# Will this change to a Trainium2 kernel pass its check?

The kernel runs 3 model parts in a row (granite350, mixerl, yuan) on the 8 cores of one Trainium2 chip. It is written with Tile and Bass and kept as a source tree under src/, which a build step joins into one file. The check builds it, runs it in the instruction-level simulator with the race detector on, and compares the outputs with a reference. The source before the change passes.

## The change

~~~diff
--- a/src/common/arena.py
+++ b/src/common/arena.py
@@ -2,7 +2,7 @@
 from src.common.isa import BANK, BF, F32, P
 CONSTS = {
     "ident": ((128,), BF), "mask": ((128,), BF), "mask_t": ((2, 128), BF), "ones": ((128,), F32), "neg": ((128,), F32),
-    "onesb": ((128,), BF), "negb": ((128,), BF), "half": ((8,), F32), "rows": ((128,), BF), "cols": ((36,), F32),
+    "onesb": ((128,), BF), "negb": ((128,), BF), "half": ((8,), F32), "rows": ((128,), BF), "cols": ((60,), F32),
 }
 GRANITE_W = {"g_wo": ((8, 128), BF), "g_wgu": ((8, 512), BF), "g_wd": ((2, 1024), BF)}
 MIXER_W = {"m_wtu": ((3, 512), BF), "m_wtd": ((4, 384), BF), "m_wup": ((8, 512), BF), "m_wdn": ((4, 1024), BF), "m_vec": ((5, 128), BF)}
@@ -17,7 +17,7 @@
     "g_nm": ((2,), BF), "g_p": ((8, 2, 128), BF), "g_rs": ((2,), F32), "g_mixn": ((128,), BF),
 }
 GRANITE_FFN = {
-    "g_xs": ((8, 128), BF), "g_mix": ((8, 128), BF), "g_mixg": ((3, 8, 128), BF), "g_x1n": ((8, 128), F32), "g_x1b": ((128,), BF),
+    "g_xs": ((8, 128), BF), "g_mix": ((8, 128), BF), "g_mixg": ((3, 8, 128), BF), "g_x1n": ((8, 128), F32), "g_x1b": ((2, 128), BF),
     "g_junk1": ((8, 128), BF), "g_x1": ((8, 65), F32), "g_x1g": ((3, 8, 65), F32), "g_hr": ((8,), F32), "g_cc": ((8,), F32),
     "g_th": ((256,), F32), "g_tmp": ((256,), F32), "g_hid": ((256,), BF), "g_hidt": ((2, 128), BF),
 }
--- a/src/common/columns.py
+++ b/src/common/columns.py
@@ -1,13 +1,15 @@
 from src.common.isa import BF
-ROWS = {"g_a": 0, "g_m": 8, "b_tu": 9, "b_td": 13, "b_up": 16, "y_g": 20}
-COUNT = 36
-def turn(k, bank, at):
+ROWS = {"g_a": 0, "g_m": 32, "b_tu": 33, "b_td": 37, "b_up": 40, "y_g": 44}
+GROUPS = [(0, 8), (32, 60)]
+COUNT = 60
+def turn(k, g, bank, at):
     nc, m = k.nc, k.t
     pe, act, dve, pool = at
-    turned = bank[:].bitcast(BF)[:, 0:COUNT]
-    nc.tensor.transpose(turned, m.rows[0:COUNT, :], m.ident[0:COUNT, 0:COUNT]).then_inc(k.pe, 1)
+    a, b = GROUPS[g]
+    turned = bank[:].bitcast(BF)[:, 0 : b - a]
+    nc.tensor.transpose(turned, m.rows[a:b, :], m.ident[a:b, a:b]).then_inc(k.pe, 1)
     nc.vector.wait_ge(k.pe, pe + 1)
-    nc.vector.tensor_copy(m.cols[:], turned).then_inc(k.dve, 1)
+    nc.vector.tensor_copy(m.cols[:, a:b], turned).then_inc(k.dve, 1)
     return pe + 1, act, dve + 1, pool
 def col(k, name, i=0):
     return k.t.cols[:, ROWS[name] + i : ROWS[name] + i + 1]
--- a/src/common/parts.py
+++ b/src/common/parts.py
@@ -1,6 +1,7 @@
 from src.common import exchange, pe as group
 from src.common.isa import P
 SLOTS, PIECES = 3, 15
+GRANITE, MIXER, YUAN = (0, 1, 2, 3, 4, 8, 9, 10), (5, 6, 7), (11, 12, 13, 14)
 def spread(k, q, at, banks, left):
     nc, s = k.nc, q % SLOTS
     pe, act, dve, pool = at
--- a/src/granite350/ffn.py
+++ b/src/granite350/ffn.py
@@ -44,7 +44,7 @@
     for half, b in enumerate(banks):
         nc.tensor.wait_ge(*left["bank", b])
         group.product(nc, k.banks[b][:], [(m.g_hidt[:, j], m.g_wd[:, j, half * 512 : half * 512 + 512]) for j in range(2)]).then_inc(k.pe, 1)
-    at = parts.spread(k, t, (pe + 2, act, dve, pool), banks, left)
+    at = parts.spread(k, parts.GRANITE[t], (pe + 2, act, dve, pool), banks, left)
     if t + SLOTS < TILES:
         nc.gpsimd.wait_ge(*left["x1 read", t])
         exchange.credit(k, k.x1_ok[s])
--- a/src/granite350/finish.py
+++ b/src/granite350/finish.py
@@ -4,13 +4,13 @@
 from src.granite350.config import RESIDUAL
 def add(k, t, at, left):
     nc, m = k.nc, k.t
-    pe, act, dve, pool = parts.collect(k, t, at, GATE[0], left)
+    pe, act, dve, pool = parts.collect(k, parts.GRANITE[t], at, GATE[0], left)
     nc.vector.wait_ge(k.pe, pe)
     nc.vector.scalar_tensor_tensor(out=m.g_y[:, t], in0=k.banks[GATE[0]][:, 0:P], scalar=RESIDUAL, in1=m.g_x1n[:, t], op0=A.mult, op1=A.add).then_inc(k.dve, 1)
     left["y0", t] = left["bank", GATE[0]] = (k.dve, dve + 1)
     nc.gpsimd.wait_ge(k.dve, dve + 1)
     to, slot, landed = (m.g_yall0, t, k.y0_in[0]) if t < 3 else (m.g_yall1, t - 3, k.y0_in[1])
     exchange.gather(k, to[:, slot], m.g_y[:, t], landed)
-    parts.release(k, t, left)
+    parts.release(k, parts.GRANITE[t], left)
     return pe, act, dve + 1, pool
 
--- a/src/granite350/output.py
+++ b/src/granite350/output.py
@@ -25,7 +25,7 @@
     nc.vector.wait_ge(k.pe, pe + 1)
     nc.vector.scalar_tensor_tensor(out=m.g_x1n[:, t], in0=b, scalar=RESIDUAL, in1=m.g_xs[:, t], op0=A.mult, op1=A.add).then_inc(k.dve, 1)
     nc.vector.wait_ge(k.dve, dve + 1)
-    nc.vector.tensor_copy(m.g_x1b[:], m.g_x1n[:, t]).then_inc(k.dve, 1)
+    nc.vector.tensor_copy(m.g_x1b[:, t % 2], m.g_x1n[:, t]).then_inc(k.dve, 1)
     nc.scalar.wait_ge(k.dve, dve + 1)
     stat = m.g_x1[:, t, 64:65]
     nc.scalar.activation(out=m.g_junk1[:, t], in_=m.g_x1n[:, t], func=F.Square, scale=2.0**-4, accum_out=stat).then_inc(k.act, 1)
@@ -38,7 +38,8 @@
     b = k.banks[GATE[1]][:].bitcast(BF)[:, 0:P]
     nc.tensor.wait_ge(*left["x1", t])
     nc.tensor.wait_ge(*left["bank", GATE[1]])
-    group.turn(nc, b, [m.g_x1b[:]], m.ident).then_inc(k.pe, 1)
+    group.turn(nc, b, [m.g_x1b[:, t % 2]], m.ident).then_inc(k.pe, 1)
+    nc.scalar.wait_ge(*left["columns"])
     nc.scalar.wait_ge(k.pe, pe + 1)
     nc.scalar.activation(out=m.g_x1[:, t, 0:64].bitcast(BF), in_=b, func=F.Copy, scale=columns.col(k, "g_m")).then_inc(k.act, 1)
     left["bank", GATE[1]] = (k.act, act + 1)
--- a/src/granite350/plan.py
+++ b/src/granite350/plan.py
@@ -7,8 +7,9 @@
     "granite350_w_gate": (None, ALL), "granite350_w_up": (None, ALL), "granite350_w_down": (ALL, None), "granite350_g_m": (ALL,),
 }
 FIRST = 0
-LOAD = {"xs": 1, "rows": 2, "wqkv": 3, "rows of others": 7, "cs": 9, "wo": 15, "wgu": 18, "wd": 22}
+LOAD = {"xs": 1, "rows": 2, "wqkv": 3, "cs": 9, "wo": 15, "wgu": 18, "wd": 22}
 X = [0, 6, 8, 16, 17, 20, 21, 23]
+ROWS_OF_OTHERS = [7, 11, 12, 13, 14]
 STATS = [(0, 3), (3, 8)]
 COUNT = 24
 def loads(k):
--- a/src/granite350/prepare.py
+++ b/src/granite350/prepare.py
@@ -2,14 +2,14 @@
 from src.common.arena import PEAKS
 from src.common.isa import A
 from src.common.stream import RING
-from src.granite350.plan import LOAD
+from src.granite350.plan import LOAD, ROWS_OF_OTHERS
 def fold(k, at, left):
     nc, m = k.nc, k.t
     nc.tensor.wait_ge(*left["ident"])
-    for n in (2, 7, 11, 12, 13, 14):
-        nc.tensor.wait_ge(k.ring[n % RING], 16 * (n // RING + 1))
-    pe, act, dve, pool = columns.turn(k, k.banks[PEAKS], at)
-    left["columns"] = left["bank", PEAKS] = (k.dve, dve)
+    n = LOAD["rows"]
+    nc.tensor.wait_ge(k.ring[n % RING], 16 * (n // RING + 1))
+    pe, act, dve, pool = columns.turn(k, 0, k.banks[PEAKS], at)
+    left["bank", PEAKS] = (k.dve, dve)
     for n in range(LOAD["wqkv"], LOAD["wqkv"] + 3):
         nc.vector.wait_ge(k.ring[n % RING], 16 * (n // RING + 1))
     nc.vector.wait_ge(k.dve, dve)
@@ -17,4 +17,12 @@
         nc.vector.tensor_scalar(out=m.g_wqkv[:, c], in0=m.g_wqkv[:, c], scalar1=columns.col(k, "g_a", c), scalar2=None, op0=A.mult).then_inc(k.dve, 1)
     left["w_qkv"] = (k.dve, dve + 8)
     return pe, act, dve + 8, pool
+def others(k, at, left):
+    nc = k.nc
+    for n in ROWS_OF_OTHERS:
+        nc.tensor.wait_ge(k.ring[n % RING], 16 * (n // RING + 1))
+    nc.tensor.wait_ge(*left["bank", PEAKS])
+    at = columns.turn(k, 1, k.banks[PEAKS], at)
+    left["columns"] = left["bank", PEAKS] = (k.dve, at[2])
+    return at
 
--- a/src/mixerl/channels.py
+++ b/src/mixerl/channels.py
@@ -2,7 +2,7 @@
 from src.common.arena import HIDDEN, MIXED_UP
 from src.common.isa import A, BF, F, P
 from src.common.stream import RING
-from src.mixerl.config import FIRST_PIECE, TILES
+from src.mixerl.config import TILES
 from src.mixerl.plan import LOAD
 def hand_out(k, at, left):
     nc, m = k.nc, k.t
@@ -54,5 +54,5 @@
                 nc.tensor.wait_ge(*left["hid", j])
             mm = nc.tensor.matmul(k.banks[b][:], lhsT=m.m_hid[:, j, i * P : i * P + P], rhs=m.m_wdn[:, j, half * 512 : half * 512 + 512], start=j == 0, stop=j == 3)
         mm.then_inc(k.pe, 1)
-    return parts.spread(k, FIRST_PIECE + i, (pe + 2, act, dve, pool), banks, left)
+    return parts.spread(k, parts.MIXER[i], (pe + 2, act, dve, pool), banks, left)
 
--- a/src/mixerl/config.py
+++ b/src/mixerl/config.py
@@ -1,4 +1,3 @@
 TOKENS, TILES = 384, 3
 EPS = 1e-6
-FIRST_PIECE = 8
 
--- a/src/mixerl/finish.py
+++ b/src/mixerl/finish.py
@@ -1,11 +1,10 @@
 from src.common import exchange, parts, pe as group
 from src.common.arena import HIDDEN, MIXED_UP
 from src.common.isa import A, BF, F, P
-from src.mixerl.config import FIRST_PIECE
 def add(k, i, at, left):
     nc, m = k.nc, k.t
     bank = MIXED_UP[i % 2]
-    pe, act, dve, pool = parts.collect(k, FIRST_PIECE + i, at, bank, left)
+    pe, act, dve, pool = parts.collect(k, parts.MIXER[i], at, bank, left)
     nc.vector.wait_ge(*left["x2 + b"])
     nc.vector.wait_ge(k.pe, pe)
     nc.vector.tensor_tensor(out=m.m_y[:, i], in0=k.banks[bank][:, 0:P], in1=m.m_x2[:, i], op=A.add).then_inc(k.dve, 1)
@@ -14,7 +13,7 @@
 def send(k, i, at, left):
     k.nc.gpsimd.wait_ge(*left["y1", i])
     exchange.gather(k, k.t.m_yall[:, i], k.t.m_y[:, i], k.y1_in)
-    parts.release(k, FIRST_PIECE + i, left)
+    parts.release(k, parts.MIXER[i], left)
     return at
 def hand_over(k, i, at, left):
     nc, m = k.nc, k.t
--- /dev/null
+++ b/src/order.py
@@ -0,0 +1,23 @@
+ORDER = [
+    ("squares", 0), ("squares", 1), ("consts",), ("turn", 0), ("prepare",), ("scales", 0), ("turn", 1), ("scales", 1), ("project", 0), ("project", 1),
+    ("others",), ("split", 0), ("split", 1), ("peak", 0, 0), ("turn", 2), ("row", 0), ("turn", 3), ("peak", 1, 0), ("project", 2), ("weights", 0),
+    ("norm", 0), ("row", 1), ("split", 2), ("project", 3), ("mix", 0), ("peak", 2, 0), ("weights", 1), ("norm", 1), ("split", 3), ("peak", 2, 1),
+    ("send", 0), ("turn", 4), ("mix", 1), ("send", 1), ("row", 2), ("turn", 5), ("resid", 0), ("peak", 3, 0), ("project", 4), ("rturn", 0),
+    ("peak", 3, 1), ("weights", 2), ("row", 3), ("norm", 2), ("split", 4), ("resid", 1), ("peak", 4, 0), ("mix", 2), ("gate", 0), ("peak", 4, 1),
+    ("project", 5), ("fold", 0), ("send", 2), ("hturn", 0), ("peak", 4, 2), ("rturn", 1), ("weights", 3), ("split", 5), ("norm", 3), ("resid", 2),
+    ("turn", 6), ("peak", 4, 3), ("down", 0), ("mix", 3), ("turn", 7), ("row", 4), ("gate", 1), ("peak", 5, 0), ("fold", 1), ("send", 3),
+    ("project", 6), ("rturn", 2), ("hturn", 1), ("peak", 5, 1), ("weights", 4), ("norm", 4), ("resid", 3), ("peak", 5, 2), ("split", 6), ("mix", 4),
+    ("down", 1), ("send", 4), ("peak", 5, 3), ("project", 7), ("row", 5), ("gate", 2), ("peak", 6, 0), ("weights", 5), ("peak", 6, 1), ("hturn", 2),
+    ("split", 7), ("rturn", 3), ("peak", 6, 2), ("add", 0), ("peak", 6, 3), ("resid", 4), ("row", 6), ("norm", 5), ("down", 2), ("peak", 7, 0),
+    ("mix", 5), ("add", 1), ("peak", 7, 1), ("mstat", 0, 1), ("mstat", 0, 0), ("weights", 6), ("rturn", 4), ("norm", 6), ("peak", 7, 2), ("send", 5),
+    ("add", 2), ("mix", 6), ("mstat", 0, 2), ("peak", 7, 3), ("gate", 3), ("mcenter", 0), ("row", 7), ("mscale", 0), ("weights", 7), ("hturn", 3),
+    ("mup",), ("norm", 7), ("mix", 7), ("resid", 5), ("down", 3), ("send", 6), ("mdn", 0), ("mdn", 1), ("mstat", 1, 0), ("mdn", 2), ("send", 7),
+    ("mstat", 1, 1), ("mstat", 1, 2), ("rturn", 5), ("gate", 4), ("hturn", 4), ("mcenter", 1), ("mscale", 1), ("resid", 6), ("mout",), ("resid", 7),
+    ("down", 4), ("rturn", 6), ("gate", 5), ("add", 3), ("fold", 2), ("fold", 3), ("rturn", 7), ("add", 4), ("fold", 4), ("mcup", 3), ("mcup", 0),
+    ("fold", 5), ("mbias",), ("fold", 6), ("mcup", 1), ("mcup", 2), ("hturn", 5), ("mcdn", 0), ("mcdn", 1), ("gate", 6), ("mcdn", 2), ("madd", 0),
+    ("msend", 0), ("down", 5), ("mhand", 0), ("madd", 1), ("hturn", 6), ("mhand", 1), ("gate", 7), ("add", 5), ("fold", 7), ("msend", 1), ("down", 6),
+    ("yscale", 1), ("yscale", 0), ("madd", 2), ("hturn", 7), ("ygate", 0, 0), ("msend", 2), ("down", 7), ("yhid", 0, 0), ("ygate", 0, 1),
+    ("yhid", 0, 1), ("add", 6), ("yturn", 0), ("add", 7), ("ygate", 1, 1), ("ygate", 1, 0), ("yhid", 1, 1), ("yhid", 1, 0), ("ydn", 0, 0),
+    ("yturn", 1), ("ydn", 0, 1), ("ydn", 1, 0), ("yadd", 0, 0), ("ydn", 1, 1), ("yadd", 0, 1), ("yadd", 1, 0), ("yadd", 1, 1),
+]
+
--- a/src/schedule.py
+++ b/src/schedule.py
@@ -1,9 +1,10 @@
-from src.common import consts, exchange, stream
+from src import order
+from src.common import consts, stream
 from src.granite350 import attend, ffn, finish as granite_finish, front, output, plan as granite_plan, prepare, scales
 from src.mixerl import channels, finish as mixer_finish, norm, plan as mixer_plan, tokens
 from src.yuan import down, fold, gate, plan as yuan_plan
 STEPS = {
-    "consts": consts.emit, "prepare": prepare.fold, "squares": scales.squares, "scales": scales.scales, "turn": front.turn, "project": front.project, "split": front.split,
+    "consts": consts.emit, "prepare": prepare.fold, "others": prepare.others, "squares": scales.squares, "scales": scales.scales, "turn": front.turn, "project": front.project, "split": front.split,
     "peak": attend.peak, "row": attend.row, "weights": attend.weights, "norm": attend.norm, "mix": attend.mix, "send": output.send_mix,
     "resid": output.residual, "rturn": output.turn, "gate": ffn.gate, "hturn": ffn.turn, "down": ffn.down, "add": granite_finish.add,
     "mstat": norm.stats, "mcenter": norm.center, "mscale": norm.scale, "mup": tokens.up, "mdn": tokens.down,
@@ -11,28 +12,6 @@
     "mhand": mixer_finish.hand_over, "msend": mixer_finish.send,
     "fold": fold.fold, "yscale": gate.scales, "ygate": gate.gate, "yhid": gate.hidden, "yturn": gate.turn, "ydn": down.down, "yadd": down.add,
 }
-def front_of(t):
-    return [("project", t), ("split", t), *[("peak", t, j) for j in range(len(attend.jobs(t)))], ("row", t), ("weights", t), ("norm", t), ("mix", t), ("send", t)]
-ORDER = [("consts",), ("squares", 0), ("turn", 0), ("prepare",), ("squares", 1), ("scales", 0), ("turn", 1), ("scales", 1)]
-for _t in range(8):
-    ORDER += [*front_of(_t), ("fold", _t)]
-    if _t < 6:
-        ORDER += [("turn", _t + 2)]
-    if _t > 1:
-        ORDER += [("resid", _t - 2), ("rturn", _t - 2)]
-    if _t > 3:
-        ORDER += [("gate", _t - 4), ("hturn", _t - 4), ("down", _t - 4)]
-    if _t > 4:
-        ORDER += [("add", _t - 5)]
-ORDER += [("mstat", 0, 0), ("mstat", 0, 1), ("mstat", 0, 2), ("mcenter", 0), ("mscale", 0), ("mup",), ("mdn", 0), ("mdn", 1), ("mdn", 2)]
-ORDER += [("mstat", 1, 0), ("mstat", 1, 1), ("mstat", 1, 2), ("mcenter", 1), ("mscale", 1), ("mout",), ("mbias",)]
-ORDER += [("resid", 6), ("rturn", 6), ("gate", 4), ("hturn", 4), ("down", 4), ("mcup", 0), ("resid", 7), ("rturn", 7), ("add", 3)]
-for _t in range(5, 8):
-    ORDER += [("gate", _t), ("hturn", _t), ("down", _t), ("mcup", _t - 4), ("add", _t - 1)]
-ORDER += [("add", 7), ("mcdn", 0), ("mcdn", 1), ("mcdn", 2)]
-ORDER += [("madd", 0), ("mhand", 0), ("madd", 1), ("mhand", 1), ("msend", 0), ("msend", 1), ("madd", 2), ("msend", 2)]
-ORDER += [("yscale", 0), ("yscale", 1), ("ygate", 0, 0), ("yhid", 0, 0), ("ygate", 0, 1), ("yhid", 0, 1), ("ygate", 1, 0), ("yhid", 1, 0), ("yturn", 0)]
-ORDER += [("ygate", 1, 1), ("yhid", 1, 1), ("ydn", 0, 0), ("ydn", 0, 1), ("yturn", 1), ("yadd", 0, 0), ("ydn", 1, 0), ("yadd", 0, 1), ("ydn", 1, 1), ("yadd", 1, 0), ("yadd", 1, 1)]
 def run(k):
     stream.issue(k, granite_plan.loads(k), granite_plan.FIRST)
     stream.issue(k, mixer_plan.loads(k), mixer_plan.FIRST)
@@ -40,7 +19,7 @@
     left["yuan loads"] = yuan_plan.loads(k)
     stream.issue(k, left["yuan loads"][0:8], yuan_plan.FIRST)
     at = (0, 0, 0, 0)
-    for what, *args in ORDER:
+    for what, *args in order.ORDER:
         at = STEPS[what](k, *args, at, left)
     return at
 
--- a/src/yuan/config.py
+++ b/src/yuan/config.py
@@ -2,5 +2,4 @@
 EPS = 1e-6
 HIDDEN = 688
 BLOCKS = [(j * 128, min(128, 688 - j * 128)) for j in range(6)]
-FIRST_PIECE = 11
 
--- a/src/yuan/down.py
+++ b/src/yuan/down.py
@@ -1,7 +1,7 @@
 from src.common import exchange, parts, pe as group
 from src.common.isa import A, P
 from src.common.stream import RING
-from src.yuan.config import BLOCKS, FIRST_PIECE
+from src.yuan.config import BLOCKS
 from src.yuan.plan import LOAD
 def down(k, i, h, at, left):
     nc, m = k.nc, k.t
@@ -14,10 +14,10 @@
         cols = slice(h * 1024 + q * 512, h * 1024 + q * 512 + 512)
         nc.tensor.wait_ge(*left["bank", b])
         group.product(nc, k.banks[b][:], [(m.y_hidt[0:n, i, j], m.y_wd[0:n, j, cols]) for j, (_, n) in enumerate(BLOCKS)]).then_inc(k.pe, 1)
-    return parts.spread(k, FIRST_PIECE + 2 * i + h, (pe + 2, act, dve, pool), banks, left)
+    return parts.spread(k, parts.YUAN[2 * i + h], (pe + 2, act, dve, pool), banks, left)
 def add(k, i, h, at, left):
     nc, m = k.nc, k.t
-    q, bank = FIRST_PIECE + 2 * i + h, 4 * i + 1 + h
+    q, bank = parts.YUAN[2 * i + h], 4 * i + 1 + h
     pe, act, dve, pool = parts.collect(k, q, at, bank, left)
     nc.vector.wait_ge(k.pe, pe)
     nc.vector.tensor_tensor(out=m.y_y[:, i, h], in0=k.banks[bank][:, 0:P], in1=m.m_y[:, i], op=A.add).then_inc(k.dve, 1)
~~~

## Review

The diff enlarges cols from 36 to 60 entries and g_x1b from 128 to 2 by 128 entries in src/common/arena.py. This read, which follows from those two hunks, is to find out where the tiles are placed and which tiles share bytes.

~~~text
$ cat -n src/common/arena.py | sed -n '1,80p'
1	from types import SimpleNamespace
2	from src.common.isa import BANK, BF, F32, P
3	CONSTS = {
4	    "ident": ((128,), BF), "mask": ((128,), BF), "mask_t": ((2, 128), BF), "ones": ((128,), F32), "neg": ((128,), F32),
5	    "onesb": ((128,), BF), "negb": ((128,), BF), "half": ((8,), F32), "rows": ((128,), BF), "cols": ((36,), F32),
6	}
7	GRANITE_W = {"g_wo": ((8, 128), BF), "g_wgu": ((8, 512), BF), "g_wd": ((2, 1024), BF)}
8	MIXER_W = {"m_wtu": ((3, 512), BF), "m_wtd": ((4, 384), BF), "m_wup": ((8, 512), BF), "m_wdn": ((4, 1024), BF), "m_vec": ((5, 128), BF)}
9	YUAN_W = {"y_w": ((8, 1376), BF), "y_wd": ((6, 2048), BF), "y_stage": ((2, 1376), BF), "y_fold": ((2, 688), F32)}
10	KEPT = {
11	    "m_bs": ((2, 3, 6), F32), "m_bg": ((2, 3, 8, 6), F32), "g_yall0": ((3, 8, 128), BF), "g_yall1": ((5, 8, 128), BF),
12	    "g_y": ((8, 128), BF), "m_y": ((3, 128), BF), "part": ((3, 1024), BF), "parts": ((3, 8, 128), BF),
13	}
14	GRANITE_FRONT = {
15	    "g_x": ((8, 1024), BF), "g_wqkv": ((8, 256), BF), "g_cs": ((8, 2, 32), BF),     "g_rstd": ((8,), F32), "g_junk": ((8, 128), BF), "g_xt": ((2, 8, 128), BF), "g_ss": ((8,), F32), "g_ssg0": ((8, 3), F32), "g_ssg1": ((8, 5), F32), "g_csr": ((2, 32), F32), "g_t1": ((3, 2, 32), F32), "g_t2": ((3, 2, 32), F32),
16	    "g_qk": ((2, 192), BF), "g_q": ((8, 2, 128), BF), "g_k": ((1024,), BF), "g_v": ((8, 66), BF), "g_nmx": ((2, 2), F32),
17	    "g_nm": ((2,), BF), "g_p": ((8, 2, 128), BF), "g_rs": ((2,), F32), "g_mixn": ((128,), BF),
18	}
19	GRANITE_FFN = {
20	    "g_xs": ((8, 128), BF), "g_mix": ((8, 128), BF), "g_mixg": ((3, 8, 128), BF), "g_x1n": ((8, 128), F32), "g_x1b": ((128,), BF),
21	    "g_junk1": ((8, 128), BF), "g_x1": ((8, 65), F32), "g_x1g": ((3, 8, 65), F32), "g_hr": ((8,), F32), "g_cc": ((8,), F32),
22	    "g_th": ((256,), F32), "g_tmp": ((256,), F32), "g_hid": ((256,), BF), "g_hidt": ((2, 128), BF),
23	}
24	MIXER = {
25	    "m_mv": ((3, 2), F32), "m_rs": ((3,), F32), "m_h": ((3, 128), F32), "m_hb": ((3, 128), BF),
26	    "m_u": ((4, 128), BF), "m_x2": ((3, 128), F32), "m_h2t": ((384,), BF), "m_h2g": ((8, 384), BF), "m_hid": ((4, 384), BF),
27	    "m_yall": ((3, 8, 128), BF), "m_junk": ((2, 128), BF), "y_t": ((130,), F32), "y_g": ((8, 130), F32),
28	}
29	YUAN = {
30	    "y_hr": ((2,), F32), "y_cc": ((2,), F32), "y_th": ((2, 688), F32), "y_tmp": ((2, 688), F32), "y_hid": ((2, 688), BF),
31	    "y_hidt": ((2, 6, 128), BF), "y_y": ((2, 2, 128), BF), "y_yall0": ((2, 8, 128), BF), "y_yall1": ((2, 8, 128), BF),
32	}
33	LAYOUT = [
34	    ("consts", CONSTS, None), ("granite_w", GRANITE_W, None), ("mixer_w", MIXER_W, None), ("yuan_w", YUAN_W, None), ("kept", KEPT, None),
35	    ("front", GRANITE_FRONT, None), ("ffn", GRANITE_FFN, None), ("mixer", MIXER, "front"), ("yuan", YUAN, "ffn"),
36	]
37	SIZE = {BF: 2, F32: 4}
38	FRONT, PEAKS, WEIGHTS, MIXED, GATE = (0, 1), 2, (3, 4), 5, (6, 7)
39	HIDDEN, MIXED_UP = (0, 1, 2, 3), (4, 5)
40	def bytes_of(shape, dtype):
41	    n = SIZE[dtype]
42	    for d in shape:
43	        n *= d
44	    return (n + 31) // 32 * 32
45	def offsets():
46	    base, end, out = {}, 0, {}
47	    for region, tensors, on in LAYOUT:
48	        at = base[region] = end if on is None else base[on]
49	        for name, (shape, dtype) in tensors.items():
50	            out[name] = at
51	            at += bytes_of(shape, dtype)
52	        end = max(end, at)
53	    return out, end
54	def slab_of(nc):
55	    return nc.sbuf_tensor("slab", [P, offsets()[1] // 4], F32)
56	def open_slab(nc):
57	    table, size = offsets()
58	    start = nc.sbuf_base - size
59	    assert start % 32 == 0
60	    return SimpleNamespace(
61	        **{name: nc.alloc_sbuf_tensor_at(name, [P, *shape], dtype, offset=start + table[name])
62	           for _, tensors, _ in LAYOUT for name, (shape, dtype) in tensors.items()})
63	def open_banks(nc):
64	    return [nc.alloc_psum_tensor(f"bank{i}", [P, BANK], F32) for i in range(8)]
~~~

"yuan" starts where "ffn" starts. In ffn, g_x1n starts at 2048+2048+6144=10240, so g_x1n[7] holds 13824 to 14336. In yuan, y_hidt starts at 32+32+5504+5504+2752=13824. The new list puts ("yturn", 0) before ("add", 7). The diff does not show whether the enlarged slab fits. Which engine writes y_hidt, in which steps, and after which waits?

~~~text
$ cat -n src/yuan/gate.py | sed -n '1,60p'
1	from src.common import exchange, pe as group, rms, swiglu
2	from src.common.isa import BF, P
3	from src.yuan.config import BLOCKS, EPS, HIDDEN
4	HALF = HIDDEN // 2
5	def scales(k, i, at, left):
6	    m = k.t
7	    sums = m.y_g[:, :, P + i : P + i + 1].rearrange("p r o -> p (r o)")
8	    at = rms.gate_scales(k, at, sums, m.y_hr[:, i : i + 1], m.y_cc[:, i : i + 1], EPS, (k.yt_in, exchange.PIECE))
9	    left["y scales", i] = at[3]
10	    return at
11	def gate(k, i, h, at, left):
12	    nc, m = k.nc, k.t
13	    pe, act, dve, pool = at
14	    x = [m.y_g[:, r, 64 * i : 64 * i + 64].bitcast(BF) for r in range(8)]
15	    nc.tensor.wait_ge(k.fold, 16)
16	    nc.tensor.wait_ge(k.yt_in, exchange.PIECE)
17	    for b, c in ((4 * i + h, h * HALF), (4 * i + 2 + h, HIDDEN + h * HALF)):
18	        nc.tensor.wait_ge(*left["bank", b])
19	        group.product(nc, k.banks[b][:, 0:HALF], [(x[r], m.y_w[:, r, c : c + HALF]) for r in range(8)]).then_inc(k.pe, 1)
20	    left["gates", i, h] = pe
21	    return pe + 2, act, dve, pool
22	def hidden(k, i, h, at, left):
23	    m, cols, pe = k.t, slice(h * HALF, h * HALF + HALF), left["gates", i, h]
24	    b = [k.banks[4 * i + 2 * j + h][:, 0:HALF] for j in range(2)]
25	    scaled = left["y scales", i]
26	    at = swiglu.activate(k, at, b[0], b[1], m.y_hr[:, i : i + 1], m.y_cc[:, i : i + 1], m.y_th[:, i, cols], m.y_tmp[:, i, cols], m.y_hid[:, i, cols], (scaled, scaled, pe + 1, pe + 2))
27	    left["bank", 4 * i + h] = left["bank", 4 * i + 2 + h] = left["y hidden", i, h] = (k.dve, at[2])
28	    return at
29	def turn(k, i, at, left):
30	    nc, m = k.nc, k.t
31	    pe, act, dve, pool = at
32	    b = k.banks[4 * i][:].bitcast(BF)
33	    nc.tensor.wait_ge(*left["y hidden", i, 1])
34	    group.turn(nc, b, [m.y_hid[:, i, a : a + n] for a, n in BLOCKS], m.ident).then_inc(k.pe, 1)
35	    nc.scalar.wait_ge(k.pe, pe + 1)
36	    nc.scalar.copy(m.y_hidt[:, i, 0:5].rearrange("p j n -> p (j n)"), b[:, 0:640]).then_inc(k.act, 1)
37	    nc.scalar.copy(m.y_hidt[0:48, i, 5], b[0:48, 640:768]).then_inc(k.act, 1)
38	    left["y turned", i] = left["bank", 4 * i] = (k.act, act + 2)
39	    return pe + 1, act + 2, dve, pool
~~~

Lines 36-37 show the Scalar engine copying into y_hidt[:, i], behind a PE count whose transpose waits for "y hidden". This read follows the diff's parts.collect and parts.release. What does collect in ("add", 7) wait for, can that order Scalar's y_hidt[0] copy before or after the read of g_x1n[7], and do the piece numbers of parts.GRANITE, MIXER and YUAN meet in the slots in list order?

~~~text
$ cat -n src/common/parts.py | sed -n '1,60p'
1	from src.common import exchange, pe as group
2	from src.common.isa import P
3	SLOTS, PIECES = 3, 15
4	def spread(k, q, at, banks, left):
5	    nc, s = k.nc, q % SLOTS
6	    pe, act, dve, pool = at
7	    if q >= SLOTS:
8	        nc.vector.wait_ge(k.parts_ok[s], exchange.CREDIT * (q // SLOTS))
9	        nc.scalar.wait_ge(k.parts_ok[s], exchange.CREDIT * (q // SLOTS))
10	    nc.vector.wait_ge(k.pe, pe - 1)
11	    nc.vector.tensor_copy(k.t.part[:, s, 0:512], k.banks[banks[0]][:]).then_inc(k.dve, 1)
12	    nc.scalar.wait_ge(k.pe, pe)
13	    nc.scalar.copy(k.t.part[:, s, 512:1024], k.banks[banks[1]][:]).then_inc(k.act, 1)
14	    left["bank", banks[0]], left["bank", banks[1]] = (k.dve, dve + 1), (k.act, act + 1)
15	    nc.gpsimd.wait_ge(k.dve, dve + 1)
16	    nc.gpsimd.wait_ge(k.act, act + 1)
17	    exchange.scatter(k, k.t.parts[:, s], k.t.part[:, s], k.parts_in[s])
18	    return pe, act + 1, dve + 1, pool
19	def collect(k, q, at, bank, left):
20	    nc, s = k.nc, q % SLOTS
21	    nc.tensor.wait_ge(k.parts_in[s], exchange.PIECE * (q // SLOTS + 1))
22	    nc.tensor.wait_ge(*left["bank", bank])
23	    group.total(nc, k.banks[bank][:, 0:P], k.t.parts[:, s], k.t.ident).then_inc(k.pe, 1)
24	    left["parts read", q] = (k.pe, at[0] + 1)
25	    return at[0] + 1, at[1], at[2], at[3]
26	def release(k, q, left):
27	    if q + SLOTS < PIECES:
28	        k.nc.gpsimd.wait_ge(*left["parts read", q])
29	        exchange.credit(k, k.parts_ok[q % SLOTS])
~~~

This read follows the finish.py hunk of the diff: on which engine does ("add", 7) read g_x1n[7], and does any wait there name the Scalar engine's count?

~~~text
$ cat -n src/granite350/finish.py | sed -n '1,20p'
1	from src.common import exchange, parts
2	from src.common.arena import GATE
3	from src.common.isa import A, P
4	from src.granite350.config import RESIDUAL
5	def add(k, t, at, left):
6	    nc, m = k.nc, k.t
7	    pe, act, dve, pool = parts.collect(k, t, at, GATE[0], left)
8	    nc.vector.wait_ge(k.pe, pe)
9	    nc.vector.scalar_tensor_tensor(out=m.g_y[:, t], in0=k.banks[GATE[0]][:, 0:P], scalar=RESIDUAL, in1=m.g_x1n[:, t], op0=A.mult, op1=A.add).then_inc(k.dve, 1)
10	    left["y0", t] = left["bank", GATE[0]] = (k.dve, dve + 1)
11	    nc.gpsimd.wait_ge(k.dve, dve + 1)
12	    to, slot, landed = (m.g_yall0, t, k.y0_in[0]) if t < 3 else (m.g_yall1, t - 3, k.y0_in[1])
13	    exchange.gather(k, to[:, slot], m.g_y[:, t], landed)
14	    parts.release(k, t, left)
15	    return pe, act, dve + 1, pool
~~~

In src/common/parts.py lines 21-22, collect waits on PE for parts_in and for the last user of its bank, which for add is GATE[0], bank 6. In finish.py lines 8-9 the Vector engine reads g_x1n[:, t] after the PE count alone. Next, from the two enlarged tiles: where do slab and sbuf limits appear, and who uses "columns", rows, ROWS and cols across src?

~~~text
$ grep -rnE 'slab|sbuf_base|sbuf_size|"columns"|\brows\b|ROWS|columns\.|\.cols\b|GATE|FIRST_PIECE|g_x1n|g_x1b|"x1' src
src/main.py:10:    with arena.slab_of(nc):
src/common/kit.py:6:    k = SimpleNamespace(tc=tc, nc=nc, ins=ins, t=arena.open_slab(nc), banks=arena.open_banks(nc))
src/common/kit.py:10:    for name in ("mix", "x1", "parts"):
src/common/arena.py:5:    "onesb": ((128,), BF), "negb": ((128,), BF), "half": ((8,), F32), "rows": ((128,), BF), "cols": ((36,), F32),
src/common/arena.py:20:    "g_xs": ((8, 128), BF), "g_mix": ((8, 128), BF), "g_mixg": ((3, 8, 128), BF), "g_x1n": ((8, 128), F32), "g_x1b": ((128,), BF),
src/common/arena.py:38:FRONT, PEAKS, WEIGHTS, MIXED, GATE = (0, 1), 2, (3, 4), 5, (6, 7)
src/common/arena.py:54:def slab_of(nc):
src/common/arena.py:55:    return nc.sbuf_tensor("slab", [P, offsets()[1] // 4], F32)
src/common/arena.py:56:def open_slab(nc):
src/common/arena.py:58:    start = nc.sbuf_base - size
src/common/columns.py:2:ROWS = {"g_a": 0, "g_m": 8, "b_tu": 9, "b_td": 13, "b_up": 16, "y_g": 20}
src/common/columns.py:8:    nc.tensor.transpose(turned, m.rows[0:COUNT, :], m.ident[0:COUNT, 0:COUNT]).then_inc(k.pe, 1)
src/common/columns.py:10:    nc.vector.tensor_copy(m.cols[:], turned).then_inc(k.dve, 1)
src/common/columns.py:13:    return k.t.cols[:, ROWS[name] + i : ROWS[name] + i + 1]
src/common/pe.py:8:        rows, cols = b.shape
src/common/pe.py:9:        last = nc.tensor.transpose(out[0:cols, at : at + rows], b, ident[0:rows, 0:rows])
src/common/pe.py:10:        at += rows
src/granite350/output.py:2:from src.common.arena import GATE
src/granite350/output.py:17:    b = k.banks[GATE[0]][:, 0:P]
src/granite350/output.py:21:    nc.tensor.wait_ge(*left["bank", GATE[0]])
src/granite350/output.py:26:    nc.vector.scalar_tensor_tensor(out=m.g_x1n[:, t], in0=b, scalar=RESIDUAL, in1=m.g_xs[:, t], op0=A.mult, op1=A.add).then_inc(k.dve, 1)
src/granite350/output.py:28:    nc.vector.tensor_copy(m.g_x1b[:], m.g_x1n[:, t]).then_inc(k.dve, 1)
src/granite350/output.py:31:    nc.scalar.activation(out=m.g_junk1[:, t], in_=m.g_x1n[:, t], func=F.Square, scale=2.0**-4, accum_out=stat).then_inc(k.act, 1)
src/granite350/output.py:32:    left["bank", GATE[0]] = (k.dve, dve + 1)
src/granite350/output.py:33:    left["x1", t], left["mix read", t] = (k.dve, dve + 2), (k.pe, pe + 1)
src/granite350/output.py:38:    b = k.banks[GATE[1]][:].bitcast(BF)[:, 0:P]
src/granite350/output.py:39:    nc.tensor.wait_ge(*left["x1", t])
src/granite350/output.py:40:    nc.tensor.wait_ge(*left["bank", GATE[1]])
src/granite350/output.py:41:    group.turn(nc, b, [m.g_x1b[:]], m.ident).then_inc(k.pe, 1)
src/granite350/output.py:43:    nc.scalar.activation(out=m.g_x1[:, t, 0:64].bitcast(BF), in_=b, func=F.Copy, scale=columns.col(k, "g_m")).then_inc(k.act, 1)
src/granite350/output.py:44:    left["bank", GATE[1]] = (k.act, act + 1)
src/granite350/plan.py:2:from src.common.columns import ROWS
src/granite350/plan.py:10:LOAD = {"xs": 1, "rows": 2, "wqkv": 3, "rows of others": 7, "cs": 9, "wo": 15, "wgu": 18, "wd": 22}
src/granite350/plan.py:17:    rows = lambda name: g[name].rearrange("(c p) n -> p c n", p=P)
src/granite350/plan.py:22:        return m.rows[ROWS[to] : ROWS[to] + src.shape[0], :], src
src/granite350/plan.py:23:    cs = [(m.g_cs[:, :, i], rows(n)) for i, n in enumerate(("cos", "sin"))]
src/granite350/plan.py:24:    out = [x[0], (m.g_xs[:], rows("x")[:, :, bass.ds(core * P, P)]), row("g_a", "granite350_g_a")]
src/granite350/plan.py:25:    out += [(m.g_wqkv[:, :, 0:128], rows("w_q")), (m.g_wqkv[:, :, 128:192], rows("w_k")), (m.g_wqkv[:, :, 192:256], rows("w_v"))]
src/granite350/plan.py:27:    out += [(m.g_wo[:], rows("w_o")), x[3], x[4], (m.g_wgu[:, :, 0:256], rows("w_gate")), (m.g_wgu[:, :, 256:512], rows("w_up"))]
src/granite350/plan.py:28:    out += [x[5], x[6], (m.g_wd[:], rows("w_down")), x[7]]
(76 lines in all)
~~~

This grep follows slab_of and open_slab in src/common/arena.py: what capacity per partition does the library give the slab?

~~~text
$ grep -rnE 'sbuf_base\b.*=|sbuf_size|SBUF_PARTITION|usable_sbuf|sbuf_top|sbuf_limit' lib/concourse
(library or docs, not printed)
~~~

The grep shows g_x1n written in output.py line 26 and no Scalar write to it, but its listing was cut before prepare.py; the lib grep gave no figure for the partition size. This read follows output.py 17-44: what orders the two halves of g_x1b and g_m's column around ("resid", t) and ("rturn", t)?

~~~text
$ cat -n src/granite350/output.py | sed -n '1,50p'
1	from src.common import columns, exchange, pe as group
2	from src.common.arena import GATE
3	from src.common.isa import A, BF, F, P
4	from src.common.stream import RING
5	from src.granite350.config import RESIDUAL, SLOTS, TILES
6	from src.granite350.plan import LOAD
7	def send_mix(k, t, at, left):
8	    nc, m, s = k.nc, k.t, t % SLOTS
9	    nc.gpsimd.wait_ge(*left["mix", t])
10	    if t >= SLOTS:
11	        nc.gpsimd.wait_ge(k.mix_ok[s], exchange.CREDIT * (t // SLOTS))
12	    exchange.gather(k, m.g_mixg[:, s], m.g_mix[:, t], k.mix_in[s])
13	    return at
14	def residual(k, t, at, left):
15	    nc, m, s = k.nc, k.t, t % SLOTS
16	    pe, act, dve, pool = at
17	    b = k.banks[GATE[0]][:, 0:P]
18	    n = LOAD["wo"]
19	    nc.tensor.wait_ge(k.ring[n % RING], 16 * (n // RING + 1))
20	    nc.tensor.wait_ge(k.mix_in[s], exchange.PIECE * (t // SLOTS + 1))
21	    nc.tensor.wait_ge(*left["bank", GATE[0]])
22	    group.product(nc, b, [(m.g_mixg[:, s, r], m.g_wo[:, r]) for r in range(8)]).then_inc(k.pe, 1)
23	    n = LOAD["xs"]
24	    nc.vector.wait_ge(k.ring[n % RING], 16 * (n // RING + 1))
25	    nc.vector.wait_ge(k.pe, pe + 1)
26	    nc.vector.scalar_tensor_tensor(out=m.g_x1n[:, t], in0=b, scalar=RESIDUAL, in1=m.g_xs[:, t], op0=A.mult, op1=A.add).then_inc(k.dve, 1)
27	    nc.vector.wait_ge(k.dve, dve + 1)
28	    nc.vector.tensor_copy(m.g_x1b[:], m.g_x1n[:, t]).then_inc(k.dve, 1)
29	    nc.scalar.wait_ge(k.dve, dve + 1)
30	    stat = m.g_x1[:, t, 64:65]
31	    nc.scalar.activation(out=m.g_junk1[:, t], in_=m.g_x1n[:, t], func=F.Square, scale=2.0**-4, accum_out=stat).then_inc(k.act, 1)
32	    left["bank", GATE[0]] = (k.dve, dve + 1)
33	    left["x1", t], left["mix read", t] = (k.dve, dve + 2), (k.pe, pe + 1)
34	    return pe + 1, act + 1, dve + 2, pool
35	def turn(k, t, at, left):
36	    nc, m, s = k.nc, k.t, t % SLOTS
37	    pe, act, dve, pool = at
38	    b = k.banks[GATE[1]][:].bitcast(BF)[:, 0:P]
39	    nc.tensor.wait_ge(*left["x1", t])
40	    nc.tensor.wait_ge(*left["bank", GATE[1]])
41	    group.turn(nc, b, [m.g_x1b[:]], m.ident).then_inc(k.pe, 1)
42	    nc.scalar.wait_ge(k.pe, pe + 1)
43	    nc.scalar.activation(out=m.g_x1[:, t, 0:64].bitcast(BF), in_=b, func=F.Copy, scale=columns.col(k, "g_m")).then_inc(k.act, 1)
44	    left["bank", GATE[1]] = (k.act, act + 1)
45	    nc.gpsimd.wait_ge(k.act, act + 1)
46	    if t >= SLOTS:
47	        nc.gpsimd.wait_ge(k.x1_ok[s], exchange.CREDIT * (t // SLOTS))
48	    exchange.gather(k, m.g_x1g[:, s], m.g_x1[:, t], k.x1_in[s])
49	    if t + SLOTS < TILES:
50	        nc.gpsimd.wait_ge(*left["mix read", t])
~~~

This read follows plan.py lines 10-28 of the grep: which load numbers fill the rows 32 to 60, and are they those of ROWS_OF_OTHERS, 7 and 11 to 14?

~~~text
$ cat -n src/granite350/plan.py | sed -n '8,40p'
8	}
9	FIRST = 0
10	LOAD = {"xs": 1, "rows": 2, "wqkv": 3, "rows of others": 7, "cs": 9, "wo": 15, "wgu": 18, "wd": 22}
11	X = [0, 6, 8, 16, 17, 20, 21, 23]
12	STATS = [(0, 3), (3, 8)]
13	COUNT = 24
14	def loads(k):
15	    m = k.t
16	    g = {n[len("granite350_") :]: v for n, v in k.ins.items() if n.startswith("granite350_")}
17	    rows = lambda name: g[name].rearrange("(c p) n -> p c n", p=P)
18	    core = k.nc.sync.partition_id()
19	    x = [(m.g_x[:, t], g["x"][t * P : t * P + P]) for t in range(8)]
20	    def row(to, name):
21	        src = k.ins[name].rearrange("(c p) -> c p", p=P)
22	        return m.rows[ROWS[to] : ROWS[to] + src.shape[0], :], src
23	    cs = [(m.g_cs[:, :, i], rows(n)) for i, n in enumerate(("cos", "sin"))]
24	    out = [x[0], (m.g_xs[:], rows("x")[:, :, bass.ds(core * P, P)]), row("g_a", "granite350_g_a")]
25	    out += [(m.g_wqkv[:, :, 0:128], rows("w_q")), (m.g_wqkv[:, :, 128:192], rows("w_k")), (m.g_wqkv[:, :, 192:256], rows("w_v"))]
26	    out += [x[1], row("g_m", "granite350_g_m"), x[2], *cs, row("b_tu", "mixerl_b_tu0"), row("b_td", "mixerl_b_td0"), row("b_up", "mixerl_b_c0up"), row("y_g", "yuan_g_m")]
27	    out += [(m.g_wo[:], rows("w_o")), x[3], x[4], (m.g_wgu[:, :, 0:256], rows("w_gate")), (m.g_wgu[:, :, 256:512], rows("w_up"))]
28	    out += [x[5], x[6], (m.g_wd[:], rows("w_down")), x[7]]
29	    assert len(out) == COUNT
30	    return out
~~~

This read follows the diff's STEPS and the new order, where ("mstat", 0, 1) precedes ("peak", 7, 2): what does mixerl/norm.py wait for before it writes the mixer tiles that start where the front tiles start?

~~~text
$ cat -n src/mixerl/norm.py | sed -n '1,60p'
1	from src.common import exchange, rms
2	from src.common.isa import A, P
3	from src.common.stream import RING
4	from src.mixerl.config import EPS, TILES
5	from src.mixerl.plan import LOAD
6	def block(k, n):
7	    return k.t.g_y if n == 0 else k.t.m_x2
8	def stats(k, n, i, at, left):
9	    nc, m = k.nc, k.t
10	    pe, act, dve, pool = at
11	    nc.vector.wait_ge(*left["y0" if n == 0 else "x2", i])
12	    nc.vector.bn_stats(out=m.m_bs[:, n, i], in_=block(k, n)[:, i]).then_inc(k.dve, 1)
13	    if i == TILES - 1:
14	        nc.gpsimd.wait_ge(k.dve, dve + 1)
15	        exchange.gather(k, m.m_bg[:, n], m.m_bs[:, n], k.stat_in[n], "R p i s -> S p i R s")
16	    return pe, act, dve + 1, pool
17	def center(k, n, at, left):
18	    nc, m = k.nc, k.t
19	    pe, act, dve, pool = at
20	    nc.vector.wait_ge(k.stat_in[n], exchange.PIECE)
21	    for i in range(TILES):
22	        nc.vector.bn_aggr(out=m.m_mv[:, i], in_=m.m_bg[:, n, i].rearrange("p r s -> p (r s)")).then_inc(k.dve, 1)
23	    nc.vector.wait_ge(k.dve, dve + 3)
24	    rms.inverse_root(k, (pe, act, dve + 3, pool), m.m_mv[:, :, 1], m.m_rs[:], EPS)
25	    j = LOAD["vec"] + 2 * n
26	    nc.vector.wait_ge(k.ring[j % RING], 16 * (j // RING + 1))
27	    for i in range(TILES):
28	        nc.vector.scalar_tensor_tensor(out=m.m_h[:, i], in0=block(k, n)[:, i], scalar=m.m_mv[:, i, 0:1], in1=m.m_vec[:, 2 * n], op0=A.subtract, op1=A.mult).then_inc(k.dve, 1)
29	        left["centered", n, i] = (k.dve, dve + 5 + i)
30	    left["deviation", n] = (k.pool, pool + 1)
31	    return pe, act, dve + 7, pool + 1
32	def scale(k, n, at, left):
33	    nc, m = k.nc, k.t
34	    pe, act, dve, pool = at
35	    j = LOAD["vec"] + 2 * n + 1
36	    nc.vector.wait_ge(k.ring[j % RING], 16 * (j // RING + 1))
37	    nc.vector.wait_ge(*left["deviation", n])
38	    for i in range(TILES):
39	        nc.vector.wait_ge(*left["centered", n, i])
40	        nc.vector.scalar_tensor_tensor(out=m.m_hb[:, i], in0=m.m_h[:, i], scalar=m.m_rs[:, i : i + 1], in1=m.m_vec[:, 2 * n + 1], op0=A.mult, op1=A.add).then_inc(k.dve, 1)
41	        left["h", n, i] = (k.dve, dve + 1 + i)
42	    return pe, act, dve + 3, pool
~~~

This read follows the diff's STEPS entries for peak, row, weights, norm and mix, which the new list interleaves: what do the PE waits for banks and the Scalar waits there go by?

~~~text
$ cat -n src/granite350/attend.py | sed -n '1,80p'
1	from src.common import pe as group
2	from src.common.arena import MIXED, PEAKS, WEIGHTS
3	from src.common.isa import A, BF, F, P, X
4	from src.granite350.config import SCALE
5	def jobs(t):
6	    n = (t + 1) * P
7	    return [(0, 2, 0, n)] if t < 2 else [(h, h + 1, a, min(a + 512, n)) for h in range(2) for a in range(0, n, 512)]
8	def peak(k, t, j, at, left):
9	    nc, m = k.nc, k.t
10	    pe, act, dve, pool = at
11	    bank = k.banks[PEAKS]
12	    h0, h1, a, b = jobs(t)[j]
13	    w = b - a
14	    nc.tensor.wait_ge(*left["qk", t])
15	    nc.tensor.wait_ge(*left["bank", PEAKS])
16	    for h in range(h0, h1):
17	        s = bank[:, (h - h0) * w : (h - h0) * w + w]
18	        mm = nc.tensor.matmul(s, lhsT=m.g_q[0:64, t, h], rhs=m.g_k[0:64, a:b], start=True, stop=b <= t * P)
19	        if b > t * P:
20	            mm = nc.tensor.matmul(s[:, w - P : w], lhsT=m.ident[:], rhs=m.mask[:], start=False, stop=True)
21	    mm.then_inc(k.pe, 1)
22	    to = m.g_nm[:, h0:h1] if t < 4 else m.g_nmx[:, h0, a // 512 : a // 512 + 1]
23	    nc.vector.wait_ge(k.pe, pe + 1)
24	    nc.vector.tensor_reduce(out=to, in_=bank[:, 0 : (h1 - h0) * w].rearrange("p (h n) -> p h n", n=w), axis=X, op=A.max, negate=True).then_inc(k.dve, 1)
25	    dve += 1
26	    if t >= 4 and j == 3:
27	        nc.vector.wait_ge(k.dve, dve)
28	        nc.vector.tensor_tensor(out=m.g_nm[:], in0=m.g_nmx[:, :, 0], in1=m.g_nmx[:, :, 1], op=A.min).then_inc(k.dve, 1)
29	        dve += 1
30	    left["bank", PEAKS] = (k.dve, dve)
31	    return pe + 1, act, dve, pool
32	def row(k, t, at, left):
33	    nc, m = k.nc, k.t
34	    pe, act, dve, pool = at
35	    bank = k.banks[PEAKS]
36	    nc.tensor.wait_ge(*left["bank", PEAKS])
37	    for h in range(2):
38	        mm = nc.tensor.matmul(bank[64:65, h * P : h * P + P], lhsT=m.g_nm[:, h : h + 1], rhs=m.ident[:], start=True, stop=True)
39	    mm.then_inc(k.pe, 1)
40	    nc.scalar.wait_ge(k.pe, pe + 1)
41	    nc.scalar.copy(m.g_q[64:65, t].rearrange("p h n -> p (h n)"), bank[64:65, 0:256]).then_inc(k.act, 1)
42	    left["row", t] = left["bank", PEAKS] = (k.act, act + 1)
43	    return pe + 1, act + 1, dve, pool
44	def weights(k, t, at, left):
45	    nc, m = k.nc, k.t
46	    pe, act, dve, pool = at
47	    pv = k.banks[MIXED]
48	    pairs = (t + 2) // 2
49	    nc.tensor.wait_ge(*left["row", t])
50	    for p in range(pairs + 1):
51	        if p < pairs:
52	            keys = range(2 * p, min(2 * p + 2, t + 1))
53	            s = k.banks[WEIGHTS[p % 2]]
54	            nc.tensor.wait_ge(*left["bank", WEIGHTS[p % 2]])
55	            for j in keys:
56	                c = (j % 2) * 256
57	                mm = nc.tensor.matmul(s[:, c : c + 256], lhsT=m.g_k[0:65, j * P : j * P + P], rhs=m.g_q[0:65, t].rearrange("p h n -> p (h n)"), start=True, stop=j < t)
58	                if j == t:
59	                    mm = nc.tensor.matmul(s[:, c : c + 256], lhsT=m.ident[:], rhs=m.mask_t[:].rearrange("p h n -> p (h n)"), start=False, stop=True)
60	            mm.then_inc(k.pe, 1)
61	            nc.scalar.wait_ge(k.pe, pe + 1 + p)
62	            nc.scalar.activation(out=m.g_p[:, keys[0] : keys[-1] + 1].rearrange("p j h n -> p (j h n)"), in_=s[:, 0 : len(keys) * 256], func=F.Exp, scale=SCALE).then_inc(k.act, 1)
63	            left["bank", WEIGHTS[p % 2]] = (k.act, act + 1 + p)
64	        if p > 0:
65	            if p == 1:
66	                nc.tensor.wait_ge(*left["v", t])
67	                nc.tensor.wait_ge(*left["bank", MIXED])
68	            nc.tensor.wait_ge(k.act, act + p)
69	            for j in range(2 * p - 2, min(2 * p, t + 1)):
70	                for h in range(2):
71	                    mm = nc.tensor.matmul(pv[:, h * 128 : h * 128 + 65], lhsT=m.g_p[:, j, h], rhs=m.g_v[:, j, 0:65], start=j + h == 0, stop=(j, h) == (t, 1))
72	    mm.then_inc(k.pe, 1)
73	    left["mixed", t] = (k.pe, pe + pairs + 1)
74	    return pe + pairs + 1, act + pairs, dve, pool
75	def norm(k, t, at, left):
76	    nc, m = k.nc, k.t
77	    pe, act, dve, pool = at
78	    both = k.banks[MIXED][:, 0:256].rearrange("p (h n) -> p h n", h=2)
79	    nc.vector.wait_ge(*left["mixed", t])
80	    nc.vector.reciprocal(m.g_rs[:], both[:, :, 64:65].rearrange("p h o -> p (h o)")).then_inc(k.dve, 1)
~~~

In norm.py the mixer tiles start behind "y0" and stat_in. In attend.py the PE waits for banks go by left, and the Scalar waits printed are for PE counts. Plan.py gives load 7 to g_m and 11 to 14 to rows 33 to 60, matching ROWS_OF_OTHERS. Each resid t+2 follows rturn t in the new list. Capacity is still open: does a doc page give usable bytes per partition for the slab?

~~~text
$ grep -rnE '(192|208|207|224|24) ?(KiB|KB|MiB)|19660|21299|per partition|base partition' docs
(library or docs, not printed)
~~~

This grep follows left["y hidden"], left["y turned"] and left["y0"] in gate.py, norm.py and finish.py: does any line of src make Scalar's copy into y_hidt wait for the Vector read of g_x1n[7], or use a named guard between the two?

~~~text
$ grep -rnE '"y hidden"|"y turned"|"y0"|y_hidt|"y scales"|yt_in|nc\.scalar\.wait_ge' src
src/common/parts.py:9:        nc.scalar.wait_ge(k.parts_ok[s], exchange.CREDIT * (q // SLOTS))
src/common/parts.py:12:    nc.scalar.wait_ge(k.pe, pe)
src/common/kit.py:16:    k.y1_in, k.h2_in, k.yt_in = (nc.alloc_semaphore(n) for n in ("y1_in", "h2_in", "yt_in"))
src/common/arena.py:31:    "y_hidt": ((2, 6, 128), BF), "y_y": ((2, 2, 128), BF), "y_yall0": ((2, 8, 128), BF), "y_yall1": ((2, 8, 128), BF),
src/common/swiglu.py:5:    nc.scalar.wait_ge(k.pool, ready[0])
src/common/swiglu.py:6:    nc.scalar.wait_ge(k.pe, ready[2])
src/granite350/output.py:29:    nc.scalar.wait_ge(k.dve, dve + 1)
src/granite350/output.py:42:    nc.scalar.wait_ge(k.pe, pe + 1)
src/granite350/front.py:20:    nc.scalar.wait_ge(k.pe, pe + 1)
src/granite350/front.py:60:    nc.scalar.wait_ge(k.pe, pe + 1)
src/granite350/finish.py:10:    left["y0", t] = left["bank", GATE[0]] = (k.dve, dve + 1)
src/granite350/ffn.py:33:    nc.scalar.wait_ge(k.pe, pe + 1)
src/granite350/attend.py:40:    nc.scalar.wait_ge(k.pe, pe + 1)
src/granite350/attend.py:61:            nc.scalar.wait_ge(k.pe, pe + 1 + p)
src/granite350/attend.py:92:    nc.scalar.wait_ge(k.pe, pe + 1)
src/granite350/scales.py:10:    nc.scalar.wait_ge(k.ring[n % RING], 16 * (n // RING + 1))
src/mixerl/tokens.py:21:        nc.scalar.wait_ge(k.pe, pe + j + 1)
src/mixerl/norm.py:11:    nc.vector.wait_ge(*left["y0" if n == 0 else "x2", i])
src/mixerl/channels.py:40:    nc.scalar.wait_ge(k.pe, pe + 1)
src/mixerl/finish.py:27:    nc.scalar.wait_ge(*left["y1", i])
src/mixerl/finish.py:35:        exchange.gather(k, m.y_g[:], m.y_t[:], k.yt_in)
src/yuan/down.py:12:    nc.tensor.wait_ge(*left["y turned", i])
src/yuan/down.py:16:        group.product(nc, k.banks[b][:], [(m.y_hidt[0:n, i, j], m.y_wd[0:n, j, cols]) for j, (_, n) in enumerate(BLOCKS)]).then_inc(k.pe, 1)
src/yuan/gate.py:8:    at = rms.gate_scales(k, at, sums, m.y_hr[:, i : i + 1], m.y_cc[:, i : i + 1], EPS, (k.yt_in, exchange.PIECE))
src/yuan/gate.py:9:    left["y scales", i] = at[3]
src/yuan/gate.py:16:    nc.tensor.wait_ge(k.yt_in, exchange.PIECE)
src/yuan/gate.py:25:    scaled = left["y scales", i]
src/yuan/gate.py:27:    left["bank", 4 * i + h] = left["bank", 4 * i + 2 + h] = left["y hidden", i, h] = (k.dve, at[2])
src/yuan/gate.py:33:    nc.tensor.wait_ge(*left["y hidden", i, 1])
src/yuan/gate.py:35:    nc.scalar.wait_ge(k.pe, pe + 1)
src/yuan/gate.py:36:    nc.scalar.copy(m.y_hidt[:, i, 0:5].rearrange("p j n -> p (j n)"), b[:, 0:640]).then_inc(k.act, 1)
src/yuan/gate.py:37:    nc.scalar.copy(m.y_hidt[0:48, i, 5], b[0:48, 640:768]).then_inc(k.act, 1)
src/yuan/gate.py:38:    left["y turned", i] = left["bank", 4 * i] = (k.act, act + 2)
src/yuan/fold.py:9:    nc.scalar.wait_ge(*left["columns"])
src/yuan/fold.py:13:        nc.scalar.wait_ge(k.ring[n % RING], 16 * (n // RING + 1))
src/yuan/fold.py:15:            nc.scalar.wait_ge(k.fold, 2 * c - 1 + i)
~~~

The src grep shows every Scalar wait by name; gate.py line 35 waits for the transpose on PE, and no wait there names ("add", 7). The docs give about 208 KiB usable per partition, in memories/01-sbuf.md. The closed hazards are the row loads, part slots and g_x1b list order; front.py and the slab sum were not worked through. Does the run report unordered access to bytes 13824 to 14336?

## Verdict

1. The change reorders the steps, splits the column turn, doubles g_x1b and renumbers the part pieces.
2. Placement (arena.py 19-36): yuan lies on ffn. g_x1n starts at 2048+2048+6144=10240, so g_x1n[7] is 13824 to 14336. y_hidt starts at 32+32+5504+5504+2752=13824, so y_hidt[0] covers those bytes.
3. Before: ("add", 7) stood ahead of all yuan steps but the folds. Its Vector read (finish.py 9) preceded yhid on Vector, and yturn waits for "y hidden" (gate.py 33).
4. Now: ("yturn", 0) stands before ("add", 7). "y hidden", 0, 1 is a Vector count from before that read. Scalar waits for the transpose (gate.py 35), then writes y_hidt[0] (36). The add's Vector read waits for PE (finish.py 8); collect waits for parts_in and bank 6 (parts.py 21-22), last released by ("add", 6) on Vector. Nothing orders the Scalar write with the Vector read of g_x1n[7].
5. Part slots: spreads run in order 0 to 14, and each credit's release stands earlier in the list, so parts.py 7-9 and 26-29 hold. plan.py 24-26 puts g_m and the other rows in loads 7 and 11-14, which others waits for. resid t+2 follows rturn t for g_x1b.
6. Open, weighed as likely harmless: slab size against about 208 KiB, front.py, and mixer tiles on front.
7. The risk that weighs most is step 4: a data race.

Forecast: data race.

## The check

~~~text
tile_stack_granite350_mixerl_yuan.py: 34 modules, 997 lines
E   concourse.bass_interp.WorkerRaceCondition: Worker process crashed during simulation: 1 (exit code 1), 2 (exit code 1), 4 (exit code 1), 5 (exit code 1), 6 (exit code 1), 7 (exit code 1)
E   Worker 1 raised bass_rust.RaceCondition: Single-core race (core 0)
E   READ(timed_kernel/g_x1n_148) without proper synchronization with prior op WRITE(timed_kernel/y_hidt_177) which is Activation instruction #136, but this READ is only synchronized with Activation instructions through #135.
E   Prior Instruction I-2547 : ACT TensorCopy wait:S[pe]>=183 out=[dt.bfloat16@timed_kernel/y_hidt_177_set:[[1536, 128], [1, 640]]] in=[dt.bfloat16@bank0_set:[[1024, 128], [1, 640]]]  update:S[act]++1 layer=timed_kernel
E   Current Instruction I-2560 : DVE TensorScalarPtr wait:S[pe]>=184 out=[dt.bfloat16@timed_kernel/g_y_120_set+896:[[1024, 128], [1, 128]]] in=[dt.float32@bank6_set:[[512, 128], [1, 128]], 0.263, dt.float32@timed_kernel/g_x1n_148_set+896:[[1024, 128], [1, 128]]] op0=AluOpType.mult reverse0=False op1=AluOpType.add reverse1=False apply_transpose=False is_tensor_scalar_addr=False is_scalar_tensor_tensor=True is_tensor_tensor_scan=False negate_second_output=False  update:S[dve]++1 layer=timed_kernel
E   Prior WRITE AP: PhysicalAccessPattern(ap=[[1536, 128], [1, 640]], offset=0, dtype=dt.bfloat16, dynamic_ap_info=None, memref='timed_kernel/y_hidt_177', memsetref='timed_kernel/y_hidt_177_set', shape_register=None, bass_ap=None)
E   Current READ AP: PhysicalAccessPattern(ap=[[1024, 128], [1, 128]], offset=896, dtype=dt.float32, dynamic_ap_info=None, memref='timed_kernel/g_x1n_148', memsetref='timed_kernel/g_x1n_148_set', shape_register=None, bass_ap=None)
E   Shadow view of prior WRITE:1037
E   Shadow view of current READ:788
E   Prior Instruction Traceback:
E     File "test_sim_stack_granite350_mixerl_yuan.py", line 1161, in test_tile_stack_granite350_mixerl_yuan
E       _rtest()
E     File "test_sim_stack_granite350_mixerl_yuan.py", line 867, in test_tile_stack_granite350_mixerl_yuan
E       _ret = tile_stack_granite350_mixerl_yuan_kernel(tc, ins, outs)
E     File "src/main.py:14, in tile_stack_granite350_mixerl_yuan_kernel
E       schedule__run(k)
E     File "src/schedule.py:23, in schedule__run
E       at = schedule__STEPS[what](k, *args, at, left)
E     File "src/yuan/gate.py:36, in yuan_gate__turn
E       nc.scalar.copy(m.y_hidt[:, i, 0:5].rearrange("p j n -> p (j n)"), b[:, 0:640]).then_inc(k.act, 1)
E   Current Instruction Traceback:
E     File "test_sim_stack_granite350_mixerl_yuan.py", line 1161, in test_tile_stack_granite350_mixerl_yuan
E       _rtest()
E     File "test_sim_stack_granite350_mixerl_yuan.py", line 867, in test_tile_stack_granite350_mixerl_yuan
E       _ret = tile_stack_granite350_mixerl_yuan_kernel(tc, ins, outs)
E     File "src/main.py:14, in tile_stack_granite350_mixerl_yuan_kernel
E       schedule__run(k)
E     File "src/schedule.py:23, in schedule__run
E       at = schedule__STEPS[what](k, *args, at, left)
E     File "src/granite350/finish.py:9, in granite350_finish__add
E       nc.vector.scalar_tensor_tensor(out=m.g_y[:, t], in0=k.banks[common_arena__GATE[0]][:, 0:common_isa__P], scalar=granite350_config__RESIDUAL, in1=m.g_x1n[:, t], op0=common_isa__A.mult, op1=common_isa__A.add).then_inc(k.dve, 1)
E   caused by RuntimeError: in instruction I-2560: OpDebugInfo(OpDebugInfoData { op_name: None, tensorizer_id: None, filename: Some("tile_stack_granite350_mixerl_yuan.py"), lineno: Some(434), bass_funcname: Some("granite350_finish__add"), kernel_name: Some("test_tile_stack_granite350_mixerl_yuan:timed_kernel"), 
E   (The other workers' errors are in this exception's `raised`, and on stderr.)
1 failed
~~~

## Finding the cause

The race detector names Scalar's write of y_hidt (gate.py line 36) against Vector's read of g_x1n (finish.py line 9). Workers 2, 4, 5, 6 and 7 also raised. This grep of check.log, which follows from that message, is to find out: does any other worker name a different pair of accesses?

~~~text
$ grep -rnE 'without proper synchronization|Worker [0-9]+ raised|Current Instruction I-|Prior Instruction I-|[Dd]eadlock' check.log
366:E   Worker 1 raised bass_rust.RaceCondition: Single-core race (core 0)
367:E   READ(timed_kernel/g_x1n_148) without proper synchronization with prior op WRITE(timed_kernel/y_hidt_177) which is Activation instruction #136, but this READ is only synchronized with Activation instructions through #135.
369:E   Prior Instruction I-2547 : ACT TensorCopy wait:S[pe]>=183 out=[dt.bfloat16@timed_kernel/y_hidt_177_set:[[1536, 128], [1, 640]]] in=[dt.bfloat16@bank0_set:[[1024, 128], [1, 640]]]  update:S[act]++1 layer=timed_kernel
370:E   Current Instruction I-2560 : DVE TensorScalarPtr wait:S[pe]>=184 out=[dt.bfloat16@timed_kernel/g_y_120_set+896:[[1024, 128], [1, 128]]] in=[dt.float32@bank6_set:[[512, 128], [1, 128]], 0.263, dt.float32@timed_kernel/g_x1n_148_set+896:[[1024, 128], [1, 128]]] op0=AluOpType.mult reverse0=False op1=AluOpType.add r
~~~

This read follows the order.py hunk of the diff: how do the last lines of ORDER stand in the file, and which steps lie between ("yhid", 0, 1) and ("ygate", 1, 1)?

~~~text
$ cat -n src/order.py | sed -n '14,23p'
14	    ("mup",), ("norm", 7), ("mix", 7), ("resid", 5), ("down", 3), ("send", 6), ("mdn", 0), ("mdn", 1), ("mstat", 1, 0), ("mdn", 2), ("send", 7),
15	    ("mstat", 1, 1), ("mstat", 1, 2), ("rturn", 5), ("gate", 4), ("hturn", 4), ("mcenter", 1), ("mscale", 1), ("resid", 6), ("mout",), ("resid", 7),
16	    ("down", 4), ("rturn", 6), ("gate", 5), ("add", 3), ("fold", 2), ("fold", 3), ("rturn", 7), ("add", 4), ("fold", 4), ("mcup", 3), ("mcup", 0),
17	    ("fold", 5), ("mbias",), ("fold", 6), ("mcup", 1), ("mcup", 2), ("hturn", 5), ("mcdn", 0), ("mcdn", 1), ("gate", 6), ("mcdn", 2), ("madd", 0),
18	    ("msend", 0), ("down", 5), ("mhand", 0), ("madd", 1), ("hturn", 6), ("mhand", 1), ("gate", 7), ("add", 5), ("fold", 7), ("msend", 1), ("down", 6),
19	    ("yscale", 1), ("yscale", 0), ("madd", 2), ("hturn", 7), ("ygate", 0, 0), ("msend", 2), ("down", 7), ("yhid", 0, 0), ("ygate", 0, 1),
20	    ("yhid", 0, 1), ("add", 6), ("yturn", 0), ("add", 7), ("ygate", 1, 1), ("ygate", 1, 0), ("yhid", 1, 1), ("yhid", 1, 0), ("ydn", 0, 0),
21	    ("yturn", 1), ("ydn", 0, 1), ("ydn", 1, 0), ("yadd", 0, 0), ("ydn", 1, 1), ("yadd", 0, 1), ("yadd", 1, 0), ("yadd", 1, 1),
22	]
~~~

This read follows gate.py line 26, which calls swiglu.activate: which engines write y_th, y_tmp and y_hid, and which Vector count does "y hidden" hold that the transpose waits for?

~~~text
$ cat -n src/common/swiglu.py | sed -n '1,25p'
1	from src.common.isa import A, F
2	def activate(k, at, g, u, half_r, scale, th, tmp, out, ready):
3	    nc = k.nc
4	    pe, act, dve, pool = at
5	    nc.scalar.wait_ge(k.pool, ready[0])
6	    nc.scalar.wait_ge(k.pe, ready[2])
7	    nc.scalar.activation(out=th, in_=g, func=F.Tanh, scale=half_r).then_inc(k.act, 1)
8	    nc.vector.wait_ge(k.act, act + 1)
9	    nc.vector.scalar_tensor_tensor(out=tmp, in0=th, scalar=1.0, in1=g, op0=A.add, op1=A.mult).then_inc(k.dve, 1)
10	    nc.vector.wait_ge(k.pool, ready[1])
11	    nc.vector.wait_ge(k.pe, ready[3])
12	    nc.vector.wait_ge(k.dve, dve + 1)
13	    nc.vector.scalar_tensor_tensor(out=out, in0=u, scalar=scale, in1=tmp, op0=A.mult, op1=A.mult).then_inc(k.dve, 1)
14	    return pe, act + 1, dve + 2, pool
~~~

The grep of check.log shows one pair, worker 1's: g_x1n read against y_hidt write; it shows none of the other workers' pairs. Order.py line 20 has ("yhid", 0, 1), ("add", 6), ("yturn", 0), ("add", 7). swiglu.py line 13 writes y_hid on Vector, and "y hidden" is that count, taken before ("add", 7). Does the race end once the add is listed first and the Scalar copy waits for its Vector count?

The detector names Scalar's copy into y_hidt (gate.py line 36, instruction 136) against Vector's read of g_x1n, offset 896 of the tile, so g_x1n[7] (finish.py line 9). Both tiles cover bytes 13824 to 14336 of the shared region. The copy waits for the transpose on PE, which waits for "y hidden", a Vector count from ("yhid", 0, 1). The old list had ("add", 7) before every yhid, so that count covered the read. The new line 20 of order.py puts ("yhid", 0, 1) before ("add", 7), so the count no longer covers it. Listing ("add", 7) ahead of ("yturn", 0) alone would not suffice, because the count from ("yhid", 0, 1) would still precede the add. The copy is therefore given a wait for left["y0", 7], the add's Vector count from finish.py line 10, which exists once the add is listed first.

~~~diff
--- a/src/order.py
+++ b/src/order.py
@@ -17,7 +17,7 @@
     ("fold", 5), ("mbias",), ("fold", 6), ("mcup", 1), ("mcup", 2), ("hturn", 5), ("mcdn", 0), ("mcdn", 1), ("gate", 6), ("mcdn", 2), ("madd", 0),
     ("msend", 0), ("down", 5), ("mhand", 0), ("madd", 1), ("hturn", 6), ("mhand", 1), ("gate", 7), ("add", 5), ("fold", 7), ("msend", 1), ("down", 6),
     ("yscale", 1), ("yscale", 0), ("madd", 2), ("hturn", 7), ("ygate", 0, 0), ("msend", 2), ("down", 7), ("yhid", 0, 0), ("ygate", 0, 1),
-    ("yhid", 0, 1), ("add", 6), ("yturn", 0), ("add", 7), ("ygate", 1, 1), ("ygate", 1, 0), ("yhid", 1, 1), ("yhid", 1, 0), ("ydn", 0, 0),
+    ("yhid", 0, 1), ("add", 6), ("add", 7), ("yturn", 0), ("ygate", 1, 1), ("ygate", 1, 0), ("yhid", 1, 1), ("yhid", 1, 0), ("ydn", 0, 0),
     ("yturn", 1), ("ydn", 0, 1), ("ydn", 1, 0), ("yadd", 0, 0), ("ydn", 1, 1), ("yadd", 0, 1), ("yadd", 1, 0), ("yadd", 1, 1),
 ]
 
--- a/src/yuan/gate.py
+++ b/src/yuan/gate.py
@@ -32,6 +32,7 @@
     b = k.banks[4 * i][:].bitcast(BF)
     nc.tensor.wait_ge(*left["y hidden", i, 1])
     group.turn(nc, b, [m.y_hid[:, i, a : a + n] for a, n in BLOCKS], m.ident).then_inc(k.pe, 1)
+    nc.scalar.wait_ge(*left["y0", 7])
     nc.scalar.wait_ge(k.pe, pe + 1)
     nc.scalar.copy(m.y_hidt[:, i, 0:5].rearrange("p j n -> p (j n)"), b[:, 0:640]).then_inc(k.act, 1)
     nc.scalar.copy(m.y_hidt[0:48, i, 5], b[0:48, 640:768]).then_inc(k.act, 1)
~~~

The check likely passes. Scalar's y_hidt copy then follows Vector's read of g_x1n[7], and ("add", 7) waits for nothing that the yturn step provides, so no cycle is expected. A further race behind this one, in the mixer tiles placed on front, remains possible but unlikely.

~~~text
tile_stack_granite350_mixerl_yuan.py: 34 modules, 998 lines
E   concourse.bass_interp.WorkerRaceCondition: Worker process crashed during simulation: 1 (exit code 1), 2 (exit code 1), 3 (exit code 1), 4 (exit code 1), 5 (exit code 1), 6 (exit code 1), 7 (exit code 1), 8 (exit code 1)
E   Worker 1 raised bass_rust.RaceCondition: Single-core race (core 0)
E   READ(timed_kernel/y_hid_176) without proper synchronization with prior op WRITE(timed_kernel/y_hid_176) which is DVE instruction #262, but this READ is only synchronized with DVE instructions through #260.
E   Prior Instruction I-2623 : DVE TensorScalarPtr wait:S[dve]>=245 out=[dt.bfloat16@timed_kernel/y_hid_176_set+688:[[1376, 128], [1, 344]]] in=[dt.float32@bank6_set:[[512, 128], [1, 344]], dt.float32@timed_kernel/y_cc_173_set+1:[[2, 128], [1, 1]], dt.float32@timed_kernel/y_tmp_175_set+688:[[1376, 128], [1, 344]]] op0=AluOpType.mult reverse0=False op1=AluOpType.mult reverse1=False apply_transpose=False is_tensor_scalar_addr=False is_scalar_tensor_tensor=True is_tensor_tensor_scan=False negate_second_output=False  update:S[dve]++1 layer=timed_kernel
E   Current Instruction I-2655 :  PE Matmult wait:S[dve]>=244 out=[dt.bfloat16@bank4_set:[[1024, 128], [1, 128]]] in=[dt.bfloat16@timed_kernel/ident_94_set:[[128, 128], [1, 128]], dt.bfloat16@timed_kernel/y_hid_176_set+688:[[1376, 128], [1, 128]]] start_tensor_calc=True stop_tensor_calc=True is_transpose=True tile_size=(128, 128) tile_position=(0, 0)  layer=timed_kernel
E   Prior WRITE AP: PhysicalAccessPattern(ap=[[1376, 128], [1, 344]], offset=688, dtype=dt.bfloat16, dynamic_ap_info=None, memref='timed_kernel/y_hid_176', memsetref='timed_kernel/y_hid_176_set', shape_register=None, bass_ap=None)
E   Current READ AP: PhysicalAccessPattern(ap=[[1376, 128], [1, 128]], offset=688, dtype=dt.bfloat16, dynamic_ap_info=None, memref='timed_kernel/y_hid_176', memsetref='timed_kernel/y_hid_176_set', shape_register=None, bass_ap=None)
E   Shadow view of prior WRITE:1075
E   Shadow view of current READ:1086
E   Prior Instruction Traceback:
E     File "test_sim_stack_granite350_mixerl_yuan.py", line 1161, in test_tile_stack_granite350_mixerl_yuan
E       _rtest()
E     File "test_sim_stack_granite350_mixerl_yuan.py", line 867, in test_tile_stack_granite350_mixerl_yuan
E       _ret = tile_stack_granite350_mixerl_yuan_kernel(tc, ins, outs)
E     File "src/main.py:14, in tile_stack_granite350_mixerl_yuan_kernel
E       schedule__run(k)
E     File "src/schedule.py:23, in schedule__run
E       at = schedule__STEPS[what](k, *args, at, left)
E     File "src/yuan/gate.py:26, in yuan_gate__hidden
E       at = common_swiglu__activate(k, at, b[0], b[1], m.y_hr[:, i : i + 1], m.y_cc[:, i : i + 1], m.y_th[:, i, cols], m.y_tmp[:, i, cols], m.y_hid[:, i, cols], (scaled, scaled, pe + 1, pe + 2))
E     File "src/common/swiglu.py:13, in common_swiglu__activate
E       nc.vector.scalar_tensor_tensor(out=out, in0=u, scalar=scale, in1=tmp, op0=common_isa__A.mult, op1=common_isa__A.mult).then_inc(k.dve, 1)
E   Current Instruction Traceback:
E     File "test_sim_stack_granite350_mixerl_yuan.py", line 1161, in test_tile_stack_granite350_mixerl_yuan
E       _rtest()
E     File "test_sim_stack_granite350_mixerl_yuan.py", line 867, in test_tile_stack_granite350_mixerl_yuan
E       _ret = tile_stack_granite350_mixerl_yuan_kernel(tc, ins, outs)
E     File "src/main.py:14, in tile_stack_granite350_mixerl_yuan_kernel
E       schedule__run(k)
E     File "src/schedule.py:23, in schedule__run
E       at = schedule__STEPS[what](k, *args, at, left)
E     File "src/yuan/gate.py:34, in yuan_gate__turn
E       common_pe__turn(nc, b, [m.y_hid[:, i, a : a + n] for a, n in yuan_config__BLOCKS], m.ident).then_inc(k.pe, 1)
E     File "src/common/pe.py:9, in common_pe__turn
E       last = nc.tensor.transpose(out[0:cols, at : at + rows], b, ident[0:rows, 0:rows])
E   caused by RuntimeError: in instruction I-2655: OpDebugInfo(OpDebugInfoData { op_name: None, tensorizer_id: None, filename: Some("tile_stack_granite350_mixerl_yuan.py"), lineno: Some(146), bass_funcname: Some("common_pe__turn"), kernel_name: Some("test_tile_stack_granite350_mixerl_yuan:timed_kernel"), 
E   (The other workers' errors are in this exception's `raised`, and on stderr.)
1 failed
~~~

The g_x1n race is gone. The detector now names ("yhid", 1, 0)'s Vector write of y_hid against ("yturn", 1): order.py lists half 1 before half 0, and gate.py waits for half 1 alone. This read follows the yuan steps of that list: which banks and waits does down.py use?

~~~text
$ cat -n src/yuan/down.py | sed -n '1,40p'
1	from src.common import exchange, parts, pe as group
2	from src.common.isa import A, P
3	from src.common.stream import RING
4	from src.yuan.config import BLOCKS
5	from src.yuan.plan import LOAD
6	def down(k, i, h, at, left):
7	    nc, m = k.nc, k.t
8	    pe, act, dve, pool = at
9	    banks = (4 * i + 1, 4 * i + 2) if h == 0 else (4 * i + 3, 4 * i)
10	    for n in range(LOAD["wd"], LOAD["wd"] + 6):
11	        nc.tensor.wait_ge(k.ring[n % RING], 16 * (n // RING + 1))
12	    nc.tensor.wait_ge(*left["y turned", i])
13	    for q, b in enumerate(banks):
14	        cols = slice(h * 1024 + q * 512, h * 1024 + q * 512 + 512)
15	        nc.tensor.wait_ge(*left["bank", b])
16	        group.product(nc, k.banks[b][:], [(m.y_hidt[0:n, i, j], m.y_wd[0:n, j, cols]) for j, (_, n) in enumerate(BLOCKS)]).then_inc(k.pe, 1)
17	    return parts.spread(k, parts.YUAN[2 * i + h], (pe + 2, act, dve, pool), banks, left)
18	def add(k, i, h, at, left):
19	    nc, m = k.nc, k.t
20	    q, bank = parts.YUAN[2 * i + h], 4 * i + 1 + h
21	    pe, act, dve, pool = parts.collect(k, q, at, bank, left)
22	    nc.vector.wait_ge(k.pe, pe)
23	    nc.vector.tensor_tensor(out=m.y_y[:, i, h], in0=k.banks[bank][:, 0:P], in1=m.m_y[:, i], op=A.add).then_inc(k.dve, 1)
24	    left["bank", bank] = (k.dve, dve + 1)
25	    nc.gpsimd.wait_ge(k.dve, dve + 1)
26	    exchange.gather(k, (m.y_yall0, m.y_yall1)[i][:, h], m.y_y[:, i, h], k.y2_in[i])
27	    parts.release(k, q, left)
28	    return pe, act, dve + 1, pool
~~~

This read follows order.py line 16, where ("mcup", 3) stands before ("mcup", 0): do the steps of src/mixerl/channels.py wait for each index by name, or does one wait rely on ascending order as the yuan transpose did?

~~~text
$ cat -n src/mixerl/channels.py | sed -n '7,58p'
7	def hand_out(k, at, left):
8	    nc, m = k.nc, k.t
9	    pe, act, dve, pool = at
10	    bank = MIXED_UP[1]
11	    b = k.banks[bank][:].bitcast(BF)[:, 0 : TILES * P]
12	    nc.tensor.wait_ge(*left["bank", bank])
13	    for i in range(TILES):
14	        nc.tensor.wait_ge(*left["h", 1, i])
15	        mm = nc.tensor.transpose(b[:, i * P : i * P + P], m.m_hb[:, i], m.ident[:])
16	    mm.then_inc(k.pe, 1)
17	    nc.vector.wait_ge(k.pe, pe + 1)
18	    nc.vector.tensor_copy(m.m_h2t[:], b).then_inc(k.dve, 1)
19	    left["bank", bank] = (k.dve, dve + 1)
20	    nc.gpsimd.wait_ge(k.dve, dve + 1)
21	    exchange.gather(k, m.m_h2g[:], m.m_h2t[:], k.h2_in)
22	    return pe + 1, act, dve + 1, pool
23	def add_bias(k, at, left):
24	    nc, m = k.nc, k.t
25	    n = LOAD["vec"] + 4
26	    nc.vector.wait_ge(k.ring[n % RING], 16 * (n // RING + 1))
27	    nc.vector.wait_ge(*left["h", 1, TILES - 1])
28	    nc.vector.tensor_tensor(out=m.m_x2[:], in0=m.m_x2[:], in1=m.m_vec[:, 4:5].broadcast_to([P, TILES, P]), op=A.add).then_inc(k.dve, 1)
29	    left["x2 + b"] = (k.dve, at[2] + 1)
30	    return at[0], at[1], at[2] + 1, at[3]
31	def up(k, j, at, left):
32	    nc, m = k.nc, k.t
33	    pe, act, dve, pool = at
34	    n = LOAD["wup"]
35	    b = k.banks[HIDDEN[j]][:, 0 : TILES * P]
36	    nc.tensor.wait_ge(k.ring[n % RING], 16 * (n // RING + 1))
37	    nc.tensor.wait_ge(k.h2_in, exchange.PIECE)
38	    nc.tensor.wait_ge(*left["bank", HIDDEN[j]])
39	    group.product(nc, b, [(m.m_wup[:, r, j * P : j * P + P], m.m_h2g[:, r]) for r in range(8)]).then_inc(k.pe, 1)
40	    nc.scalar.wait_ge(k.pe, pe + 1)
41	    nc.scalar.activation(out=m.m_hid[:, j], in_=b, func=F.Gelu_apprx_tanh, bias=columns.col(k, "b_up", j)).then_inc(k.act, 1)
42	    left["hid", j] = left["bank", HIDDEN[j]] = (k.act, act + 1)
43	    return pe + 1, act + 1, dve, pool
44	def down(k, i, at, left):
45	    nc, m = k.nc, k.t
46	    pe, act, dve, pool = at
47	    banks = (MIXED_UP, HIDDEN[0:2], HIDDEN[2:4])[i]
48	    n = LOAD["wdn"]
49	    nc.tensor.wait_ge(k.ring[n % RING], 16 * (n // RING + 1))
50	    for half, b in enumerate(banks):
51	        nc.tensor.wait_ge(*left["bank", b])
52	        for j in range(4):
53	            if (i, half) == (0, 0):
54	                nc.tensor.wait_ge(*left["hid", j])
55	            mm = nc.tensor.matmul(k.banks[b][:], lhsT=m.m_hid[:, j, i * P : i * P + P], rhs=m.m_wdn[:, j, half * 512 : half * 512 + 512], start=j == 0, stop=j == 3)
56	        mm.then_inc(k.pe, 1)
57	    return parts.spread(k, parts.MIXER[i], (pe + 2, act, dve, pool), banks, left)
~~~

This read follows gate.py line 8 and order.py line 19, where ("yscale", 1) stands before ("yscale", 0): what temporaries and counts does gate_scales in src/common/rms.py use, and does each index have its own?

~~~text
$ cat -n src/common/rms.py | sed -n '1,40p'
1	from src.common.isa import A, X
2	def inverse_root(k, at, x, out, eps):
3	    nc = k.nc
4	    pe, act, dve, pool = at
5	    nc.vector.tensor_scalar(out=out, in0=x, scalar1=eps, scalar2=None, op0=A.add).then_inc(k.dve, 1)
6	    nc.gpsimd.wait_ge(k.dve, dve + 1)
7	    nc.gpsimd.tensor_tensor(out=out, in0=out, in1=k.t.half[:, 0 : out.shape[1]], op=A.pow).then_inc(k.pool, 1)
8	    return pe, act, dve + 1, pool + 1
9	def scale(k, at, sums, out, eps, landed):
10	    nc = k.nc
11	    pe, act, dve, pool = at
12	    nc.vector.wait_ge(*landed)
13	    nc.vector.tensor_reduce(out=out, in_=sums, axis=X, op=A.add).then_inc(k.dve, 1)
14	    nc.vector.wait_ge(k.dve, dve + 1)
15	    return inverse_root(k, (pe, act, dve + 1, pool), out, out, eps)
16	def gate_scales(k, at, sums, half_r, scale_u, eps, landed):
17	    pe, act, dve, pool = scale(k, at, sums, half_r, 4 * eps, landed)
18	    k.nc.gpsimd.wait_ge(k.pool, pool)
19	    k.nc.gpsimd.tensor_scalar(out=scale_u, in0=half_r, scalar1=half_r, scalar2=2.0, op0=A.mult, op1=A.mult).then_inc(k.pool, 1)
20	    return pe, act, dve, pool + 1
~~~

down.py waits for "y turned" and for each bank at lines 12 to 15. channels.py waits for each "hid" index at line 54. rms.py orders its own steps, and left["y scales", i] is kept per index. gate.py line 33 trusts that half 1 comes last. Does the second race end when the transpose waits for both halves?

The detector names the PE transpose in ("yturn", 1) (gate.py, the group.turn call) reading y_hid[:, 1] from offset 688, half 0 of i = 1, while it waits for dve 244 only. That half is written by swiglu.py line 13 in ("yhid", 1, 0), behind its wait for dve 245. The transpose waits for left["y hidden", i, 1] alone, which covers half 0 only when half 0 is emitted first, as the old list did with ("yhid", 1, 0) ahead of ("yhid", 1, 1). Line 20 of order.py, from the change, has ("yhid", 1, 1) first, so half 0 carries the later Vector count. The transpose also writes bank 4, which half 0 of i = 1 reads, so the same missing wait leaves that bank unguarded. Waiting for both halves should cure both and leaves the new order alone.

~~~diff
--- a/src/yuan/gate.py
+++ b/src/yuan/gate.py
@@ -30,7 +30,8 @@
     nc, m = k.nc, k.t
     pe, act, dve, pool = at
     b = k.banks[4 * i][:].bitcast(BF)
-    nc.tensor.wait_ge(*left["y hidden", i, 1])
+    for h in range(2):
+        nc.tensor.wait_ge(*left["y hidden", i, h])
     group.turn(nc, b, [m.y_hid[:, i, a : a + n] for a, n in BLOCKS], m.ident).then_inc(k.pe, 1)
     nc.scalar.wait_ge(*left["y0", 7])
     nc.scalar.wait_ge(k.pe, pe + 1)
~~~

The check likely passes. The transpose then follows both Vector writes of y_hid and both reads of bank 4, and both yhid steps stand ahead of ("yturn", 1) in the list, so no cycle is expected. Later steps of the yuan tail have not yet been reached by the detector, so a third fault is possible.

~~~text
tile_stack_granite350_mixerl_yuan.py: 34 modules, 999 lines
Relative error of output 0 in the simulator: 1.575e-03
Relative error of output 1 in the simulator: 3.305e-03
Relative error of output 2 in the simulator: 4.399e-03
1 passed
~~~

The fix was run again with one part left out at a time (lines of the changed kernel):
- src/order.py:20: needed; without it: E   KeyError: ('y0', 7)
- src/yuan/gate.py:33: needed; without it: E   concourse.bass_interp.WorkerRaceCondition: Worker process crashed during simulation: 1 (exit code 1), 2 (exit code 1), 3 (exit code 1), 4 (exit code 1), 5 (exit code 1), 6 (exit code 1), 7 (exit c
- src/yuan/gate.py:35: needed; without it: E   concourse.bass_interp.WorkerRaceCondition: Worker process crashed during simulation: 2 (exit code 1), 3 (exit code 1), 5 (exit code 1), 6 (exit code 1), 7 (exit code 1), 8 (exit code 1)

## Why

In src/common/arena.py y_hidt[0] overlaps g_x1n[7]. The new src/order.py lists ("yhid", 0, 1) before ("add", 7), so Scalar's copy in src/yuan/gate.py waited, through PE, for a Vector count older than the add's read; the first run raised RaceCondition on that pair. With the add ahead of yturn but no Scalar wait for "y0", 7, a race was still raised, its pair not printed.

The first try left the transpose waiting for half 1 alone, though the new list has ("yhid", 1, 1) before ("yhid", 1, 0); the second run raised RaceCondition on y_hid, and waiting for both halves passed.

In both printed races the Vector access was listed after the awaited count, whereas the old list and the version that passed have those accesses at or before the counts awaited.

Read before the verdict: src/common/arena.py:1-80, src/yuan/gate.py:1-60, src/common/parts.py:1-60, src/granite350/finish.py:1-20, src/granite350/output.py:1-50, src/granite350/plan.py:8-40, src/mixerl/norm.py:1-60, src/granite350/attend.py:1-80.
